# Will this change to a Trainium2 kernel pass its check?

The kernel runs 3 model parts in a row (w2v, aftf, olmo1) on the 8 cores of one Trainium2 chip. It is written with Tile and Bass and kept as a source tree under src/, which a build step joins into one file. The check builds it, runs it in the instruction-level simulator with the race detector on, and compares the outputs with a reference. The source before the change passes.

## The change

~~~diff
--- a/src/w2v/attend.py
+++ b/src/w2v/attend.py
@@ -22,14 +22,14 @@
         return 0 <= i < len(self.todo) and (i + 1 == len(self.todo) or self.todo[i + 1][:2] != self.todo[i][:2])
     def step(self):
         K, s, i, n = self.K, self.s, self.i, len(self.todo)
+        if 0 <= i - 4 < n:
+            self.copied.append(copy(K, s, self.todo[i - 4], i - 4, self.flipped[i - 4]))
+        if 0 <= i - 3 < n:
+            self.flipped.append(flip(K, s, i - 3, self.scaled[i - 3], self.copied[-1:]))
         if i < n:
             self.exps.append(weigh(K, s, self.todo[i], i, self.exps[-2:-1], self.flipped[i - 4 : i - 3]))
         if 0 <= i - 1 < n:
             self.scaled.append(scale(K, s, i - 1, self.exps[i - 1]))
-        if 0 <= i - 4 < n:
-            self.copied.append(copy(K, s, self.todo[i - 4], i - 4, self.flipped[i - 4]))
-        if 0 <= i - 3 < n:
-            self.flipped.append(flip(K, s, i - 3, self.scaled[i - 3], self.copied[-1:]))
         if self.ends(i - 4):
             self.mixed.append(mix(K, s, *self.todo[i - 4][:2], self.copied[-2:], self.mixed[-1:]))
         self.i += 1
~~~

## Review

The change moves the copy and flip steps ahead of weigh and scale inside step() of src/w2v/attend.py. What do the functions weigh, scale, flip and copy do, which engines run them, and which waits do their last arguments carry?

~~~text
$ cat -n src/w2v/attend.py | sed -n '1,80p'
1	from src.common.section import section
2	from src.common.types import ACTF, ALU, AX
3	from src.w2v.config import BLOCK
4	def units(g, b):
5	    q0, n = g.spans[b]
6	    return [(g, b, e, q0 + 128 * i, 128 * i) for i in range(n // 128) for e in range(2)] + [(g, b, None, q0 + n - 64, n - 64)]
7	def pieces(g, b):
8	    q, end = g.spans[b][0], sum(g.spans[b])
9	    while q < end:
10	        stop = min(end, (q // 256 + 1) * 256)
11	        yield q - g.spans[b][0], q // 256, q % 256 // 32, (stop - q) // 32
12	        q = stop
13	class Attend:
14	    def __init__(self, K, groups):
15	        self.K, self.s, self.i = K, None, 0
16	        self.todo = [u for g in groups for b in range(2) for u in units(g, b)]
17	        self.exps, self.scaled, self.flipped, self.copied, self.mixed = [], [], [], [], []
18	    def into(self, s):
19	        self.s = s
20	        return self
21	    def ends(self, i):
22	        return 0 <= i < len(self.todo) and (i + 1 == len(self.todo) or self.todo[i + 1][:2] != self.todo[i][:2])
23	    def step(self):
24	        K, s, i, n = self.K, self.s, self.i, len(self.todo)
25	        if i < n:
26	            self.exps.append(weigh(K, s, self.todo[i], i, self.exps[-2:-1], self.flipped[i - 4 : i - 3]))
27	        if 0 <= i - 1 < n:
28	            self.scaled.append(scale(K, s, i - 1, self.exps[i - 1]))
29	        if 0 <= i - 4 < n:
30	            self.copied.append(copy(K, s, self.todo[i - 4], i - 4, self.flipped[i - 4]))
31	        if 0 <= i - 3 < n:
32	            self.flipped.append(flip(K, s, i - 3, self.scaled[i - 3], self.copied[-1:]))
33	        if self.ends(i - 4):
34	            self.mixed.append(mix(K, s, *self.todo[i - 4][:2], self.copied[-2:], self.mixed[-1:]))
35	        self.i += 1
36	def weigh(K, s, unit, i, pair_free, p_free):
37	    nc, a = K.nc, K.A
38	    g, b, e, q0, _ = unit
39	    q, kT, pair, p, att = a["q" + g.name], a["kT"], a.pair[i % 2], a[f"p{i % 4}"], a["att1"]
40	    st = att[:, i, :]
41	    s.pe.wait(*pair_free)
42	    for half in range(2):
43	        c = BLOCK * b + 320 * half
44	        for e1 in (0, 1) if e is None else (e,):
45	            rows = slice(64 * e1, 64 * e1 + 64)
46	            out, cols = (pair[rows, half, 0:320], slice(q0, q0 + 64)) if e is None else (pair[:, half, 0:320], slice(q0, q0 + 128))
47	            step = nc.tensor.matmul(out, lhsT=q[rows, cols], rhs=kT[rows, c : c + 320], start=True, stop=True)
48	    s.dve.wait(s.pe.tick(step))
49	    top = s.dve.tick(nc.vector.tensor_reduce(out=st[:, 0:1], in_=pair[:, :, 0:320], axis=AX.XY, op=ALU.max, negate=True))
50	    s.act.wait(top, *p_free)
51	    out = p[:, :].rearrange("p (h c) -> p h c", h=2)
52	    s.last(s.pe, q, kT)
53	    s.last(s.act, pair, att, p)
54	    return s.act.tick(nc.scalar.activation(out=out, in_=pair[:, :, 0:320], func=ACTF.Exp, bias=st[:, 0:1], scale=1.0, accum_out=st[:, 1:2]))
55	def scale(K, s, i, ready):
56	    nc, p, att = K.nc, K.A[f"p{i % 4}"], K.A["att1"]
57	    st = att[:, i, :]
58	    s.dve.wait(ready)
59	    s.dve.wait(s.dve.tick(nc.vector.reciprocal(st[:, 2:3], st[:, 1:2])))
60	    s.last(s.dve, p, att)
61	    return s.dve.tick(nc.vector.tensor_scalar(out=p[:, :], in0=p[:, :], scalar1=st[:, 2:3], scalar2=None, op0=ALU.mult))
62	def flip(K, s, i, ready, bank_free):
63	    nc, p, ps = K.nc, K.A[f"p{i % 4}"], K.A.half(4)
64	    s.pe.wait(ready, *bank_free)
65	    for r in range(5):
66	        step = nc.tensor.transpose(ps[:, 128 * r : 128 * r + 128], p[:, 128 * r : 128 * r + 128], K.A["ident"][:, :])
67	    s.last(s.pe, p, K.A["ident"], K.A.pair[2])
68	    return s.pe.tick(step)
69	def copy(K, s, unit, i, ready):
70	    nc, a = K.nc, K.A
71	    _, b, e, _, c = unit
72	    cols = a.half(4)[:, 0:640].rearrange("p (r t) -> p r t", r=5)
73	    clock, put = (s.dve, nc.vector.tensor_copy) if i % 4 == 3 else (s.act, nc.scalar.copy)
74	    clock.wait(ready)
75	    for e1 in (0, 1) if e is None else (e,):
76	        pT, n = a[f"pT{2 * b + e1}"], 64 if e is None else 128
77	        step = put(pT[:, :, c : c + n], cols[:, :, 64 * e1 : 64 * e1 + 64] if e is None else cols)
78	        s.last(clock, pT, a.pair[2])
79	    return clock.tick(step)
80	def mix(K, s, g, b, ready, bank_free):
~~~

The lines showed that weigh, flip and copy wait through clocks s.pe, s.act and s.dve, with arguments taken from lists that other steps fill. What do wait, tick and last do in the section class?

~~~text
$ cat -n src/common/section.py | sed -n '1,80p'
1	from contextlib import contextmanager
2	ENGINES = ("tensor", "scalar", "vector", "gpsimd")
3	def whole(t):
4	    return t[tuple(slice(None) for _ in t.shape)]
5	class Clock:
6	    def __init__(self, section, engine, sem):
7	        self.section, self.engine, self.sem, self.n, self.seen = section, engine, sem, 0, {}
8	    def tick(self, step):
9	        step.then_inc(self.sem, 1)
10	        self.n += 1
11	        return self, self.n
12	    def wait(self, *marks):
13	        for clock, n in marks:
14	            if clock.section is self.section and self.seen.get(clock, 0) < n:
15	                self.seen[clock] = n
16	                self.engine.wait_ge(clock.sem, n)
17	class Section:
18	    def __init__(self, nc, sems, done):
19	        self.done, self.at_end, self.loads = done, {}, {}
20	        self.sp = Clock(self, nc.sync, None)
21	        self.clocks = [Clock(self, getattr(nc, e), sem) for e, sem in zip(ENGINES, sems)]
22	        self.pe, self.act, self.dve, self.pool = self.clocks
23	    def free(self, mark, *tensors):
24	        self.done.setdefault((mark[0].sem, mark[1]), []).extend(map(whole, tensors))
25	    def last(self, clock, *tensors):
26	        for t in tensors:
27	            self.at_end[clock, t.name] = t
28	    def close(self):
29	        for (clock, _), t in self.at_end.items():
30	            self.free((clock, clock.n), t)
31	        for c in self.clocks:
32	            if c.n:
33	                self.done.setdefault((c.sem, c.n), [])
34	@contextmanager
35	def section(K, name):
36	    done = {}
37	    with K.nc.named_scope(name), K.tc.tile_critical(name=name, done=done):
38	        s = Section(K.nc, K.sems, done)
39	        yield s
40	        s.close()
~~~

The first lines of src/w2v/attend.py ended at the head of mix, with mix receiving copied and mixed values. What does the rest of the file do, who calls step, and in which section do the steps run?

~~~text
$ cat -n src/w2v/attend.py | sed -n '80,159p'
80	def mix(K, s, g, b, ready, bank_free):
81	    nc, a, n = K.nc, K.A, g.spans[b][1]
82	    out, mixed = a.bank(5)[:, 0:n], a[f"mix{g.name}_s"]
83	    s.pe.wait(*ready, *bank_free)
84	    for r in range(5):
85	        for e in range(2):
86	            rows, pT = slice(64 * e, 64 * e + 64), a[f"pT{2 * b + e}"]
87	            step = nc.tensor.matmul(out[rows, :], lhsT=a["v"][:, 5 * b + r, rows], rhs=pT[:, r, 0:n], start=r == 0, stop=r == 4)
88	            s.last(s.pe, pT, a["v"])
89	    s.dve.wait(s.pe.tick(step))
90	    for c, h, s0, ns in pieces(g, b):
91	        step = nc.vector.tensor_copy(mixed[:, s0 : s0 + ns, 32 * h : 32 * h + 32], out[:, c : c + 32 * ns].rearrange("p (s i) -> p s i", i=32))
92	    s.last(s.dve, mixed, a.pair[2])
93	    return s.dve.tick(step)
94	def steps(K, attend, n):
95	    with section(K, f"attend{attend.i}") as s:
96	        attend.into(s)
97	        for _ in range(n):
98	            attend.step()
~~~

The head of step shows that it is one turn of a pipeline; line 98 calls it in steps, whose callers were not yet seen. Where in src/ are Attend, step, into, pair, half and att1 used, so that the callers and the shared banks can be listed?

~~~text
$ grep -rnE 'Attend|\.step\(|\.into\(|half\(|\.pair\b|att1|pT[0-9{]|"ident"' src
src/olmo1/down.py:26:        s.last(s.dve, y, a.pair[2], a.pair[3])
src/olmo1/gateup.py:9:            ps, sg = a.pair[(2 * q + j) % 4], a[f"sg{j}"]
src/olmo1/gateup.py:20:            s.free(done, a.pair[(2 * q + j) % 4], sg)
src/olmo1/enter.py:16:    z, z3, vec, ps = a["zg2"], a["z3_s"], a["vec3"], a.half(2)
src/olmo1/enter.py:20:            step = nc.tensor.transpose(ps[:, 32 * k : 32 * k + 32], x, a["ident"][0:32, 0:32])
src/olmo1/enter.py:29:        s.last(s.pe, z, a["ident"])
src/olmo1/enter.py:31:        s.free((s.dve, 1), z3, a.pair[1])
src/schedule.py:41:        both = attend.Attend(K, (w2v.A, w2v.B))
src/common/arena.py:22:        self.pair = [nc.alloc_psum_tensor(f"pair{i}", [128, 2, 512], F32) for i in range(PAIRS)]
src/common/arena.py:26:        return self.pair[i // 2][:, i % 2, :]
src/common/arena.py:27:    def half(self, i):
src/common/arena.py:28:        return self.pair[i // 2][:, i % 2, :].bitcast(BF16)
src/common/mlp.py:28:            s.last(s.act, hid, a[p.vec], a.pair[3])
src/common/mlp.py:44:            s.last(e, out, a.pair[3])
src/common/mlp.py:52:            beside.into(s)
src/common/mlp.py:58:                    other.step()
src/common/project.py:22:        s.last(s.dve, z, a.pair[p.bank // 2])
src/common/project.py:26:    z, h, vec, ps = a[p.z], a[p.h], a[p.vec], a.half(p.bank + 2)
src/common/project.py:30:            step = nc.tensor.transpose(ps[:, T * k : T * k + T], x, a["ident"][p.at : p.at + T, p.at : p.at + T])
src/common/project.py:36:        s.last(s.pe, z, a["ident"])
src/common/project.py:37:        s.last(s.dve, h, vec, a.pair[p.bank // 2 + 1])
src/common/consts.py:4:    "ident": (203 * KB, (128, 128), BF16, 0, 17),
src/common/consts.py:10:    nc, f, b = K.nc, K.A["ident_f"], K.A["ident"]
src/common/finish.py:12:                    mm = nc.tensor.matmul(ps[rows, 128 * j : 128 * j + 128], lhsT=pd[:, r, T * j : T * j + T], rhs=a["ident"][:, :], start=r == 0, stop=r == 7)
src/common/finish.py:15:            s.last(s.pe, pd, a["ident"])
src/common/finish.py:16:        s.last(s.dve, x, y, a.pair[p.bank // 2])
src/aftf/mix.py:17:        step = nc.tensor.transpose(ps[:, 128 * r : 128 * r + 128], src[:, 128 * r : 128 * r + 128], K.A["ident"][:, :])
src/aftf/mix.py:40:        he = flip(K, s, a.half(3)[:, 0:512], heT, heN, heavy)
src/aftf/mix.py:44:        hv = flip(K, s, a.half(0)[:, 0:512], hvT, hvN, both)
src/aftf/mix.py:55:        s.last(s.pe, a["x1_d"], a["wk2"], a["wv2"], a["wq2"], a["bkrow"], a["ones"], a["ident"], a["nearT"])
src/aftf/mix.py:56:        s.last(s.dve, heT, hvT, sig, heN, hvN, rden, a["mix2_s"], vec, m, *a.pair[0:3])
src/aftf/mix.py:57:        s.last(s.act, heT, sig, vec, m, a.pair[1])
src/aftf/near.py:16:            ps = a.half(4 + r % 2)
src/aftf/near.py:19:                step = nc.tensor.transpose(ps[:, 128 * t : 128 * t + 128], pos[:, t, 128 * r : 128 * r + 128], a["ident"][:, :])
src/aftf/near.py:22:        s.last(s.pe, pos, a["ident"])
src/aftf/near.py:24:        s.last(s.dve, nearT, a.pair[2])
src/w2v/plan.py:19:    **{f"pT{i}": ((0, 181)[i // 2] * KB + 4480 * (i % 2), (128, 5, 448), BF16, 2, 6) for i in range(4)},
src/w2v/plan.py:49:    "att1": (63 * KB, (128, 20, 4), F32, 2, 6),
src/w2v/attend.py:13:class Attend:
src/w2v/attend.py:39:    q, kT, pair, p, att = a["q" + g.name], a["kT"], a.pair[i % 2], a[f"p{i % 4}"], a["att1"]
(60 lines in all)
~~~

The usage list named src/schedule.py line 41 as the place where Attend is made. How are the steps cut into sections there, and what runs before and after each cut?

~~~text
$ cat -n src/schedule.py | sed -n '1,80p'
1	from src.aftf import enter, mix, near
2	from src.aftf import groups as aftf_groups
3	from src.aftf import load as aftf_load
4	from src.aftf import plan as aftf_plan
5	from src.common import arena, consts, exchange, finish, mlp, project, stores
6	from src.common.context import Kernel
7	from src.olmo1 import down, gateup
8	from src.olmo1 import enter as olmo1_enter
9	from src.olmo1 import load as olmo1_load
10	from src.olmo1 import plan as olmo1_plan
11	from src.w2v import attend, load, qkv
12	from src.w2v import enter as w2v_enter
13	from src.w2v import config as w2v
14	from src.w2v import plan as w2v_plan
15	from src.w2v.groups import GROUP
16	PLAN = {**consts.PLAN, **w2v_plan.PLAN, **aftf_plan.PLAN, **olmo1_plan.PLAN}
17	def run(tc, ins, outs):
18	    nc = tc.nc
19	    with nc.sbuf_tensor("arena", [128, arena.SIZE // 4], arena.F32) as slab:
20	        K = Kernel(tc, ins, outs, arena.Arena(nc, slab, PLAN))
21	        with tc.manual_schedule():
22	            stages(K)
23	def stages(K):
24	    a, load_ = K.A, K.stream.issue
25	    A, B, (C, D) = GROUP["A"], GROUP["B"], aftf_groups.STRIPES
26	    load_(K, "first", load.first(K))
27	    load.vectors(K)
28	    load.biases(K)
29	    consts.make(K)
30	    with exchange.round_of(K, 9, "h0_d0", "h0_d1", "mixA_d", "mixB_d", "hA_d", "hB_d", "pA_d0", "pA_d1", "x1_d"):
31	        w2v_enter.run(K, 0)
32	        load.cast(K)
33	        for b in range(2):
34	            project.columns(K, w2v_enter.COLUMNS[b])
35	            gather_rows(K, f"h0_d{b}", f"h0_s{b}")
36	            if b == 0:
37	                w2v_enter.run(K, 1)
38	        load.residual(K)
39	        qkv.run(K, 0)
40	        qkv.run(K, 1, load.second(K) + aftf_load.early(K))
41	        both = attend.Attend(K, (w2v.A, w2v.B))
42	        attend.steps(K, both, 12)
43	        scatter(K, "mixA_d", "mixA_s")
44	        aftf_load.vectors(K)
45	        olmo1_load.vectors(K)
46	        aftf_load.biases(K)
47	        attend.steps(K, both, 3)
48	        project.run(K, A)
49	        attend.steps(K, both, 2)
50	        project.columns(K, A)
51	        gather_rows(K, "hA_d", "hA_s")
52	        attend.steps(K, both, 4)
53	        mlp.run(K, A, range(4))
54	        mlp.run(K, A, downs=range(4), beside=both)
55	        scatter(K, "pA_d0", "pA_s0")
56	        mlp.run(K, A, downs=range(4, 8))
57	        scatter(K, "pA_d1", "pA_s1")
58	        scatter(K, "mixB_d", "mixB_s")
59	        near.run(K)
60	        finish.run(K, A)
61	        enter.run(K, a["yA"])
62	        load_(K, "olmo1_0", olmo1_load.gate_up(K, 0))
63	        project.run(K, B)
64	        project.columns(K, aftf_groups.ENTER)
65	        gather_rows(K, "x1_d", "x1_s")
66	        project.columns(K, B)
67	        gather_rows(K, "hB_d", "hB_s")
68	        load_(K, "aftf_late", aftf_load.late(K))
69	    mix.run(K)
70	    mlp.run(K, B, range(4), loads=olmo1_load.gate_up(K, 1))
71	    with exchange.round_of(K, 11, "y0_root", "mix2_d", "h2_d0", "h2_d1", "p2_0_d0", "p2_0_d1", "p2_1_d0", "p2_1_d1", "pB_d0", "pB_d1", "z3_d"):
72	        scatter(K, "mix2_d", "mix2_s")
73	        mlp.run(K, B, downs=(0, 1, 2, 3))
74	        project.run(K, aftf_groups.PROJECT)
75	        mlp.run(K, B, downs=(4, 5))
76	        for p in (C, D):
77	            project.columns(K, p)
78	            gather_rows(K, p.hd, p.h)
79	        mlp.run(K, B, downs=(6, 7))
80	        mlp.run(K, C, range(4), range(4), loads=olmo1_load.gate_up(K, 2) + olmo1_load.gate_up(K, 3))
~~~

The usage list placed pT and att1 in src/w2v/plan.py. Where do p0 to p3, pT0 to pT3, kT, v, the q tiles and att1 lie in memory, and until when?

~~~text
$ cat -n src/w2v/plan.py | sed -n '1,70p'
1	from src.common.types import BF16, F32
2	KB = 1024
3	PLAN = {
4	    **{f"xe{b}": ((155 + 2 * b) * KB, (80, 1024), BF16, 0, 0) for b in range(2)},
5	    **{f"h0_s{b}": (159 * KB + 1280 * b, (128, 8, 80), BF16, 0, 1) for b in range(2)},
6	    **{f"h0_d{b}": (10 * KB * b, (128, 8, 640), BF16, 0, 1) for b in range(2)},
7	    "wq1": (121 * KB, (128, 8, 128), BF16, 0, 1),
8	    "wk1": (123 * KB, (128, 8, 128), BF16, 0, 1),
9	    "wv1": (125 * KB, (128, 8, 128), BF16, 0, 1),
10	    "vT": (190 * KB, (128, 640), BF16, 1, 1),
11	    "qA": (46 * KB, (128, 512), BF16, 1, 6),
12	    "qB": (47 * KB, (128, 768), BF16, 1, 6),
13	    "kT": (48 * KB + 512, (128, 1280), BF16, 1, 6),
14	    "v": (51 * KB, (128, 10, 128), BF16, 1, 6),
15	    "p0": (54 * KB, (128, 640), BF16, 2, 6),
16	    "p1": (54 * KB + 1280, (128, 640), BF16, 2, 6),
17	    "p2": (54 * KB + 2560, (128, 640), BF16, 2, 6),
18	    "p3": (54 * KB + 3840, (128, 640), BF16, 2, 6),
19	    **{f"pT{i}": ((0, 181)[i // 2] * KB + 4480 * (i % 2), (128, 5, 448), BF16, 2, 6) for i in range(4)},
20	    "wo1": (70 * KB, (128, 8, 1024), BF16, 0, 7),
21	    "wup1": (86 * KB, (128, 8, 512), BF16, 0, 9),
22	    "wdn1": (94 * KB, (128, 4, 1024), BF16, 0, 11),
23	    "xA": (102 * KB, (64, 1024), F32, 0, 8),
24	    "xB": (106 * KB, (96, 1024), F32, 0, 13),
25	    "xAb": (110 * KB, (64, 1024), BF16, 0, 1),
26	    "xBb": (112 * KB, (96, 1024), BF16, 0, 1),
27	    "mixA_s": (114 * KB, (128, 8, 64), BF16, 2, 4),
28	    "mixA_d": (115 * KB, (128, 8, 64), BF16, 0, 4),
29	    "mixB_s": (116 * KB, (128, 8, 96), BF16, 3, 7),
30	    "mixB_d": (117 * KB + 512, (128, 8, 96), BF16, 0, 7),
31	    "hA_s": (121 * KB, (128, 8, 64), BF16, 4, 6),
32	    "hB_s": (122 * KB, (128, 8, 96), BF16, 7, 9),
33	    "hA_d": (127 * KB, (128, 8, 512), BF16, 0, 6),
34	    "hB_d": (143 * KB, (128, 8, 768), BF16, 0, 9),
35	    "hidA": (155 * KB, (128, 4, 512), BF16, 6, 6),
36	    "hidB": (159 * KB, (128, 4, 768), BF16, 9, 11),
37	    **{f"pA_s{h}": (165 * KB + 4096 * h, (128, 8, 256), BF16, 6, 8) for h in range(2)},
38	    **{f"pA_d{h}": (173 * KB + 4096 * h, (128, 8, 256), BF16, 0, 8) for h in range(2)},
39	    **{f"pB_s{h}": (181 * KB + 6144 * h, (128, 8, 384), BF16, 11, 13) for h in range(2)},
40	    **{f"pB_d{h}": (143 * KB + 6144 * h, (128, 8, 384), BF16, 11, 13) for h in range(2)},
41	    "yA": (193 * KB, (64, 1024), BF16, 8, 10),
42	    "yB": (195 * KB, (96, 1024), BF16, 13, 14),
43	    "vec1_b": (199 * KB, (128, 40), BF16, 0, 0),
44	    "vec1": (197 * KB, (128, 40), F32, 0, 13),
45	    "bo1": (66 * KB, (96, 1024), BF16, 0, 1),
46	    "bd1": (68 * KB, (96, 1024), BF16, 0, 13),
47	    "st1": (62 * KB + 512, (128, 2, 16), F32, 0, 1),
48	    "stg1": (197 * KB + 768, (128, 2, 16), F32, 4, 13),
49	    "att1": (63 * KB, (128, 20, 4), F32, 2, 6),
50	    "zg": (64 * KB, (96, 1024), BF16, 4, 7),
51	}
~~~

The schedule showed cuts after steps 12, 15, 17 and 21, and marks from earlier sections are skipped. The section lines showed that tile_critical receives a done table. Which lines of docs describe tile_critical, its boundary and its done table?

~~~text
$ grep -rnE 'tile_critical|critical' docs
(library or docs, not printed)
~~~

The docs grep pointed to docs/trainium-docs/programming-models/02-tile.md lines 118 to 155. What does done= change at a section's entry, and for which engine and instruction is each wait placed?

~~~text
$ cat -n docs/trainium-docs/programming-models/02-tile.md | sed -n '116,180p'
(library or docs, not printed)
~~~

The Tile page, on sections with done=, lists a body instruction's wait for earlier work on its tensors among Tile's duties, and the ordering of two PE row tiles that write the same PSUM bank among the kernel's. What does docs/ say of row tiles and completion order on PE?

~~~text
$ grep -rnE 'row tile|row-tile|row tiling|out of order|in order|complete[s]? in' docs/trainium-docs
(library or docs, not printed)
~~~

src/schedule.py line 21 opens manual_schedule around the stages. Which lines of docs/ or its Tile page state that manual_schedule keeps the traced order on each engine?

~~~text
$ grep -rnE manual_schedule docs
(library or docs, not printed)
~~~

The step lines index units by i, and the schedule runs the steps in five places. Which field of groups A and B in src/w2v/config.py holds the spans, so that the units and the ends can be counted?

~~~text
$ cat -n src/w2v/config.py | sed -n '1,25p'
1	from dataclasses import dataclass
2	from concourse import bass
3	D, HEADS, HD, HID = 1024, 16, 64, 4096
4	BLOCK, BLOCKS, TOKENS = 640, 2, 1280
5	EPS = 1e-5
6	@dataclass(frozen=True)
7	class Group:
8	    name: str
9	    stripes: tuple
10	    spans: tuple
11	    @property
12	    def tokens(self):
13	        return 256 * len(self.stripes)
14	    @property
15	    def mine(self):
16	        return 32 * len(self.stripes)
17	A = Group("A", ((1, 2), (513, 2)), ((0, 320), (320, 192)))
18	B = Group("B", ((0, 2), (512, 2), (1024, 1)), ((0, 320), (320, 448)))
19	def rows(ap, first, step, start, n):
20	    if step == 1:
21	        return ap[bass.ds(start + first, n), :]
22	    return ap.rearrange("(n two) d -> n two d", two=2)[bass.ds(start + first // 2, n), first % 2, :]
~~~

Inside manual_schedule without engines=, the default scheduler keeps each engine's written order, though the Tile page warns against resting correctness on it. The grep for row tiles had pointed to lines 427 and 433 of the tensor engine page, on completion in order and on a bank for each row tile. What do the lines around them say of mixed tile shapes behind each other?

~~~text
$ cat -n docs/trainium-docs/engines/01-tensor-engine.md | sed -n '408,440p'
(library or docs, not printed)
~~~

The tensor engine page (line 427) has matmuls completing in program order and counts one increment on the last as safe, stated there for 16 packed tiles; for the mixed tile shapes here the point stays likely. The swapped pairs share no tensor, and the list arguments keep their values.

## Verdict

1. In step of src/w2v/attend.py, copy(i-4) and flip(i-3) now precede weigh(i) and scale(i-1); mix stays last.
2. Arguments: exps[-2:-1] is exp i-2, flipped[i-4 : i-3] is flip i-4, and scaled[i-3] and copied[-1:] also keep their values (lines 26 to 32).
3. Overwrites: weigh and scale touch pair[i % 2], att1, p of i and p of i-1; copy and flip touch half(4), pT and p of i-3. These p indices differ modulo 4. The order on each tensor is unchanged. Line 64 still guards half(4), line 50 p, line 41 the pair.
4. Deadlock: each wait names a tick emitted earlier. The new PE order, flip then weigh, needs scale(i-3) and copy(i-4), both emitted earlier; inside manual_schedule without engines= the default scheduler keeps each engine's written order.
5. Cuts after steps 12, 15, 17 and 21: section.py line 14 drops old marks, and the Tile page, for sections with done=, counts a body instruction's wait for earlier work on its tensors among Tile's duties. close() frees at final counts, which the order inside a step leaves alone. Beside mlp, i is at least 21 and the 20 units are weighed and scaled, so copy then flip is as before.
6. Semaphores: each clock is incremented by its own engine. The weightiest risk is weigh directly before mix on PE, with other tile shapes: the banks differ (pair 0 or 1 against bank 5) and matmuls likely complete in order. That point is not fully closed, but weighs little.

Forecast: passes.

## The check

~~~text
tile_stack_w2v_aftf_olmo1.py: 35 modules, 1036 lines
Relative error of output 0 in the simulator: 3.563e-03
Relative error of output 1 in the simulator: 4.766e-03
Relative error of output 2 in the simulator: 5.773e-03
1 passed
~~~

## What the pass rests on

The changed kernel passed, with errors of 3.563e-03, 4.766e-03 and 5.773e-03, so the result agrees with the answer. With copy(i-4) directly ahead of flip(i-3), line 64 makes PE wait for that copy before it writes the same bank. Does the race detector report a conflict on pair 2 once that wait is gone?

In flip of src/w2v/attend.py, bank_free is the tick of copy(i-4), which reads half(4) on ACT, or on DVE for every fourth unit. flip(i-3) writes the same half(4) on PE. Its other wait, ready, is scale(i-3) from an earlier step and does not follow that copy. Without bank_free, nothing in the section orders the transposes of flip(i-3) at line 66 behind the reads of copy(i-4) at line 77, so the race detector should report a data race, first likely between copy(0) and flip(1) at step 4.

~~~diff
--- a/src/w2v/attend.py
+++ b/src/w2v/attend.py
@@ -61,7 +61,7 @@
     return s.dve.tick(nc.vector.tensor_scalar(out=p[:, :], in0=p[:, :], scalar1=st[:, 2:3], scalar2=None, op0=ALU.mult))
 def flip(K, s, i, ready, bank_free):
     nc, p, ps = K.nc, K.A[f"p{i % 4}"], K.A.half(4)
-    s.pe.wait(ready, *bank_free)
+    s.pe.wait(ready)
     for r in range(5):
         step = nc.tensor.transpose(ps[:, 128 * r : 128 * r + 128], p[:, 128 * r : 128 * r + 128], K.A["ident"][:, :])
     s.last(s.pe, p, K.A["ident"], K.A.pair[2])
~~~

Data race: the race detector should stop the run with a conflict on pair2, between a PE transpose of line 66 and the copy of line 77, most likely on ACT, in section attend0.

~~~text
tile_stack_w2v_aftf_olmo1.py: 35 modules, 1036 lines
E   concourse.bass_interp.WorkerRaceCondition: Worker process crashed during simulation: 1 (exit code 1), 2 (exit code 1), 3 (exit code 1), 4 (exit code 1), 5 (exit code 1), 6 (exit code 1), 7 (exit code 1), 8 (exit code 1)
E   Worker 1 raised bass_rust.PsumBankConflict: PSUM bank conflict (core 0): Activation READ(pair2) and the earlier PE WRITE(pair2) both use PSUM bank 4, partitions 0-31, and nothing orders them: the earlier instruction is PE instruction #149 and engine Activation is only synchronized with PE instructions through #135. Two engines may not access one 2048-byte PSUM bank within the same 32-partition quadrant at the same time, reads included and whether or not their bytes overlap (here partitions 0-127 on PE and 0-127 on Activation): the bank is one single-ported RAM per partition and the hardware does not arbitrate. On trn2 the NEFF runs to completion and NRT reports TRAINIUM_NC_ERROR_TYPE_PSUM_COLLISION (NRT_EXEC_COMPLETED_WITH_ERR, code 1004), a colliding read can return corrupted data and a colliding Activation or DVE write is mostly dropped; measured for every pairing of a PE write, an Activation read or write and a DVE read or write in one block, clean across quadrants and across banks. Order the two with a semaphore wait, or put them on different banks. (neuron-cc's scheduler fen
E   Prior Instruction I-620 :  PE Matmult out=[dt.bfloat16@pair2_set+512:[[2048, 128], [1, 128]]] in=[dt.bfloat16@timed_kernel/ident_94_set:[[128, 128], [1, 128]], dt.bfloat16@timed_kernel/p2_114_set+512:[[640, 128], [1, 128]]] start_tensor_calc=True stop_tensor_calc=True is_transpose=True tile_size=(128, 128) tile_position=(0, 0)  update:S[steps_tensor]++1 layer=timed_kernel/attend0
E   Current Instruction I-593 : ACT TensorCopy wait:S[DMAHOSTGEN0_88]>=16 out=[dt.bfloat16@timed_kernel/pT0_116_set:[[2240, 128], [448, 5], [1, 128]]] in=[dt.bfloat16@pair2_set:[[2048, 128], [1, 640]]]  update:S[steps_scalar]++1 layer=timed_kernel/attend0
E   Prior WRITE AP: PhysicalAccessPattern(ap=[[2048, 128], [1, 128]], offset=512, dtype=dt.bfloat16, dynamic_ap_info=None, memref='pair2', memsetref='pair2_set', shape_register=None, bass_ap=None)
E   Current READ AP: PhysicalAccessPattern(ap=[[2048, 128], [1, 640]], offset=0, dtype=dt.bfloat16, dynamic_ap_info=None, memref='pair2', memsetref='pair2_set', shape_register=None, bass_ap=None)
E   Prior Instruction Traceback:
E     File "test_sim_stack_w2v_aftf_olmo1.py", line 1161, in test_tile_stack_w2v_aftf_olmo1
E       _rtest()
E     File "test_sim_stack_w2v_aftf_olmo1.py", line 867, in test_tile_stack_w2v_aftf_olmo1
E       _ret = tile_stack_w2v_aftf_olmo1_kernel(tc, ins, outs)
E     File "src/main.py:6, in tile_stack_w2v_aftf_olmo1_kernel
E       schedule__run(tc, ins, outs)
E     File "src/schedule.py:22, in schedule__run
E       schedule__stages(K)
E     File "src/schedule.py:42, in schedule__stages
E       w2v_attend__steps(K, both, 12)
E     File "src/w2v/attend.py:98, in w2v_attend__steps
E       attend.step()
E     File "src/w2v/attend.py:28, in step
E       self.flipped.append(w2v_attend__flip(K, s, i - 3, self.scaled[i - 3], self.copied[-1:]))
E     File "src/w2v/attend.py:66, in w2v_attend__flip
E       step = nc.tensor.transpose(ps[:, 128 * r : 128 * r + 128], p[:, 128 * r : 128 * r + 128], K.A["ident"][:, :])
E   Current Instruction Traceback:
E     File "test_sim_stack_w2v_aftf_olmo1.py", line 1161, in test_tile_stack_w2v_aftf_olmo1
E       _rtest()
E     File "test_sim_stack_w2v_aftf_olmo1.py", line 867, in test_tile_stack_w2v_aftf_olmo1
E       _ret = tile_stack_w2v_aftf_olmo1_kernel(tc, ins, outs)
E     File "src/main.py:6, in tile_stack_w2v_aftf_olmo1_kernel
E       schedule__run(tc, ins, outs)
E     File "src/schedule.py:22, in schedule__run
E       schedule__stages(K)
E     File "src/schedule.py:42, in schedule__stages
E       w2v_attend__steps(K, both, 12)
E     File "src/w2v/attend.py:98, in w2v_attend__steps
E       attend.step()
E     File "src/w2v/attend.py:26, in step
E       self.copied.append(w2v_attend__copy(K, s, self.todo[i - 4], i - 4, self.flipped[i - 4]))
E     File "src/w2v/attend.py:77, in w2v_attend__copy
E       step = put(pT[:, :, c : c + n], cols[:, :, 64 * e1 : 64 * e1 + 64] if e is None else cols)
E   (The other workers' errors are in this exception's `raised`, and on stderr.)
1 failed
~~~

## Why

In src/w2v/attend.py, step now issues copy(i-4) and flip(i-3) before weigh(i) and scale(i-1). Weigh and scale write pair[i % 2], att1 and the p tiles of i and i-1; copy and flip write pT and half(4) and read the p tile of i-3, so neither couple touches what the other writes. The list arguments keep their values, copy still precedes flip, and line 64 still makes PE wait for copy(i-4). The changed kernel passed; with bank_free removed, the run stopped with PsumBankConflict on pair2, between line 66's PE transpose and line 77's ACT copy. This isolates that wait, not the independence of the couples, the other waits or the section cuts. In these runs, flips reusing half(4) held where PE waited for the preceding copy out of that bank, and failed without that wait.

Read before the verdict: src/w2v/attend.py:1-80, src/common/section.py:1-80, src/w2v/attend.py:80-159, src/schedule.py:1-80, src/w2v/plan.py:1-70, docs/trainium-docs/programming-models/02-tile.md:116-180, src/w2v/config.py:1-25, docs/trainium-docs/engines/01-tensor-engine.md:408-440.
